# Will this change to a Trainium2 kernel pass its check?

The kernel runs 3 model parts in a row (qwen306, citri, f5) on the 8 cores of one Trainium2 chip. It is written with Tile and Bass and kept as a source tree under src/, which a build step joins into one file. The check builds it, runs it in the instruction-level simulator with the race detector on, and compares the outputs with a reference. The source before the change passes.

## The change

~~~diff
--- a/src/citri/gate.py
+++ b/src/citri/gate.py
@@ -11,7 +11,7 @@
     with Section(k, f"citri_gate{b}") as s:
         total = m = s.dve(nc.vector.tensor_reduce(out=t["pool"][:], in_=t["parts"][:].rearrange("p r f -> p f r"), axis=AX.X, op=ALU.add))
         s.sp.need(m)
-        k.stream.pump(s, fill)
+        k.stream.pump(s, fill, gentle=True)
         s.dve.need(m)
         m = s.dve(nc.vector.scalar_tensor_tensor(out=t["pool16"][:], in0=t["pool"][:], scalar=1.0 / POSITIONS, in1=c.span(f"b_down{b}"), op0=ALU.mult, op1=ALU.add))
         half = s.dve(nc.vector.tensor_scalar(out=t["lsh"][:, b, :], in0=c.span(f"ls{b}"), scalar1=0.5, scalar2=None, op0=ALU.mult))
--- a/src/citri/mix.py
+++ b/src/citri/mix.py
@@ -28,7 +28,7 @@
             warm(k, s, WARM["halo"], 4)
             s.pe.need(own)
             s.sp.need(own)
-            k.stream.pump(s, fill)
+            k.stream.pump(s, fill, gentle=True)
         u = []
         for i in range(CT):
             acc = part3(ar.bank(i // 3))[:, i % 3, :]
--- a/src/common/attend.py
+++ b/src/common/attend.py
@@ -49,16 +49,10 @@
         s.act.need(self.mixed[t])
         self.out[t] = self.collect(t, acc)
     def behind(self, t, h):
-        if h == 0:
-            if 0 <= t - 1 < len(self.keys):
-                self.normalize(t - 1)
-            if 0 <= t - 2 < len(self.keys):
-                self.bring(t - 2)
-        else:
-            if 0 <= t - 1 < len(self.keys):
-                self.turn(t - 1)
-            if 0 <= t - 2 < len(self.keys):
-                self.values(t - 2)
+        if t > 0:
+            self.turn(t - 1) if h else self.normalize(t - 1)
+        if t > 1:
+            self.values(t - 2) if h else self.bring(t - 2)
     def run(self):
         n = len(self.keys)
         for u in range(2 * n):
@@ -68,9 +62,12 @@
             self.softmax(u)
             self.behind(u // 2, u % 2)
             yield u
-        for t in (n, n + 1):
-            for h in range(2):
-                self.behind(t, h)
+        self.normalize(n - 1)
+        self.bring(n - 2)
+        self.values(n - 2)
+        self.turn(n - 1)
+        self.bring(n - 1)
+        self.values(n - 1)
         ar, last = self.k.arena, n - 1
         self.s.ends_at(self.turned[last], self.prob, self.k.consts.ident)
         self.s.ends_at(self.mixed[last], self.probT, self.v)
--- a/src/common/stream.py
+++ b/src/common/stream.py
@@ -1,6 +1,7 @@
 from src.common.arena import BF16, P, RING
 from src.common.order import Section
 SEMS = 12
+PIECE = 1024
 class Item:
     def __init__(self, name, cols, parts):
         self.name, self.cols, self.parts = name, cols, parts
@@ -9,7 +10,8 @@
     def __init__(self, kit):
         self.kit = kit
         self.sems = [kit.tc.alloc_semaphore(f"ring{i}") for i in range(SEMS)]
-        self.items, self.order, self.issued, self.head = {}, [], 0, 0
+        self.pair = [kit.tc.alloc_semaphore(f"piece{i}") for i in range(2)]
+        self.items, self.order, self.issued, self.head, self.flight, self.count = {}, [], 0, 0, [], 0
     def plan(self, loads):
         for name, cols, parts in loads:
             self.items[name] = item = Item(name, cols, parts)
@@ -22,10 +24,10 @@
     def overwritten(self, item):
         end = item.at + 2 * item.cols
         return [o for o in self.order[: self.order.index(item)] if o.at < end and item.at < o.at + 2 * o.cols]
-    def fill(self, last, *after):
+    def fill(self, last, gentle=False):
         with Section(self.kit, f"stream_{last}") as s:
-            self.pump(s, last)
-    def pump(self, s, last, engines=()):
+            self.pump(s, last, gentle=gentle)
+    def pump(self, s, last, engines=(), gentle=False):
         while self.issued < len(self.order):
             item = self.order[self.issued]
             self.issued += 1
@@ -33,12 +35,35 @@
                 assert before.freed, f"{item.name} would overwrite {before.name}, still in use"
                 if before.freed[0] is s:
                     s.sp.need(before.freed[1])
-            for j, (view, src) in enumerate(item.parts):
-                item.mark = s.dma(item.sem, view(item.t), src, engines[j] if engines else None)
             item.section = s
-            s.ends_at(item.mark, item.t)
+            if gentle:
+                self.pieces(s, item)
+            else:
+                for j, (view, src) in enumerate(item.parts):
+                    item.mark = s.dma(item.sem, view(item.t), src, engines[j] if engines else None)
+                s.ends_at(item.mark, item.t)
             if item.name == last:
-                return item
+                break
+        self.settle(s, 0)
+        return item
+    def pieces(self, s, item):
+        for view, src in item.parts:
+            dst = view(item.t)
+            n = dst.shape[1]
+            step = max(1, PIECE // dst.shape[-1]) if len(dst.shape) == 3 else n
+            for c in range(0, n, step):
+                self.settle(s, 1)
+                cut = slice(c, min(c + step, n))
+                self.flight.append([s.dma(self.pair[self.count % 2], dst[:, cut], src[:, cut]), None])
+                self.count += 1
+        self.flight[-1][1] = item
+    def settle(self, s, most):
+        while len(self.flight) > most:
+            mark, item = self.flight.pop(0)
+            s.sp.need(mark)
+            if item:
+                item.mark = s.sp(self.kit.nc.sync.nop())
+                s.ends_at(item.mark, item.t)
     def use(self, s, name):
         item = self.items[name]
         assert item.section is not None, f"{name} is not loaded yet"
--- a/src/f5/attention.py
+++ b/src/f5/attention.py
@@ -17,7 +17,7 @@
         nc.scalar.preload_act_table(ACT.Exp)
         s.ends_at(marks[0], f["hS"])
         s.ends_at(marks[-1], f["xb"], k.t["y1T"], f["mb"], f["nrm"], f["mod"], f["mod1"])
-def qkv(k, s, fill):
+def qkv(k, s):
     nc, f, c, ar = k.nc, k.f, k.consts, k.arena
     item, loaded = k.stream.use(s, "fqkv")
     warm(k, s, WARM["gather"], 7)
@@ -28,9 +28,6 @@
         for kk in range(KT):
             m = nc.tensor.matmul(ar.bank(j), w[:, kk, 128 * j : 128 * j + 128], f["hA"][:, :, kk, :], start=kk == 0, stop=kk == KT - 1)
         last = s.pe(m)
-        if j == 0:
-            s.sp.need(last)
-            k.stream.pump(s, fill)
         s.act.need(last)
         biased.append(s.act(nc.scalar.activation(f["qb"][:, j, :], ar.bank(j), ACT.Identity, bias=bias, scale=scale)))
     out = []
@@ -54,10 +51,10 @@
     s.ends_at(v, f["qb"])
     s.ends_at(out[1], f["t1"], f["t2"], f["turn"], f["cosT"], f["sinT"], f["bk8"], c.cols[2])
     return out[1], v
-def attention(k, fill):
+def attention(k):
     nc, f = k.nc, k.f
     with Section(k, "f5_attention") as s:
-        ready = qkv(k, s, fill)
+        ready = qkv(k, s)
         def scores(u, acc):
             i, h = u // 2, 64 * (u % 2)
             s.pe.need(*ready)
--- a/src/qwen306/attention.py
+++ b/src/qwen306/attention.py
@@ -1,7 +1,8 @@
 from src.common.attend import Attention
 from src.common.order import Section
-from src.qwen306.config import A_TILES, B_TILES, TILES
+from src.qwen306.config import A_TILES, B_TILES
 from src.qwen306.qkv import STEPS, Qkv
+ORDER = (0, 1, 2, 3, 7, 6, 5, 4)
 EARLY = 4
 def place_of(q, i):
     if i in A_TILES:
@@ -14,26 +15,26 @@
     with Section(k, "qwen_attention") as s:
         x = Qkv(k, s)
         def scores(u, acc):
-            i, h = u // 2, u % 2
+            i, h = ORDER[u // 2], u % 2
             n = 128 * (i + 1)
             for c0 in range(0, n, 512):
                 c1 = min(c0 + 512, n)
                 nc.tensor.matmul(acc[:, c0:c1], q["qkT"][:, h, 128 * i : 128 * i + 128], q["qkT"][:, 2, c0:c1], start=True, stop=c1 < n)
             return nc.tensor.matmul(acc[:, n - 128 : n], c.ident[:], c.mask[:], start=False, stop=True)
         def collect(t, acc):
-            dst, ns = place_of(q, t)
+            dst, ns = place_of(q, ORDER[t])
             return s.act(nc.scalar.copy(dst, acc.rearrange("p (h s t) -> p s h t", h=2, s=ns)))
         def room(u):
-            keys = x.ev_r[u // 2]
+            keys = x.ev_r[ORDER[u // 2]]
             if u < 2 * EARLY:
                 return ar.bank(7 * (u % 2)), (keys, a.exp.get(u - 2), x.ev_t[7])
             return ar.psum[u % 2], (keys, a.exp.get(u - 2), a.exp.get(u - 3), x.ev_r[7], x.ev_q[7])
-        a = Attention(k, s, [i + 1 for i in range(TILES)], q, 64, scores, collect, room, lambda u: u < 2 * EARLY or 7 in x.ev_r)
+        a = Attention(k, s, [i + 1 for i in ORDER], q, 64, scores, collect, room, lambda u: u < 2 * EARLY or 7 in x.ev_r)
         units = a.run()
         for t in range(STEPS):
-            x.step(t)
             if t >= STEPS - EARLY:
                 next(units), next(units)
+            x.step(t)
         for _ in units:
             pass
         x.close()
--- a/src/qwen306/qkv.py
+++ b/src/qwen306/qkv.py
@@ -3,7 +3,7 @@
 from src.qwen306.plan import QKV
 ALU, ACT = mybir.AluOpType, mybir.ActivationFunctionType
 STEPS = TILES + 5
-TURN_X, TURN_HEADS, PROJECT = 0, 1, 2
+TURN_X, TURN_HEADS, PROJECT = (0, 7), 1, (2, 3)
 class Qkv:
     def __init__(self, k, s):
         self.k, self.s, st = k, s, k.q["stat"]
@@ -12,10 +12,10 @@
         self.item, _ = k.stream.use(s, "wqkv")
         self.pe_t, self.ev_t, self.pe_q, self.ev_q, self.roped, self.pe_r, self.ev_r, self.rstd, self.sums, self.ee = ({} for _ in range(10))
     def step(self, t):
+        if t < TILES:
+            self.turn_x(t)
         if t == 1:
             self.scale_weights()
-        if t < TILES:
-            self.turn_x(t)
         if t == 3:
             self.rope_tables()
         if 3 <= t < TILES + 3:
@@ -26,8 +26,8 @@
             self.turn_heads(t - 5)
     def turn_x(self, i):
         nc, q, s = self.k.nc, self.k.q, self.s
-        bank = self.k.arena.bank16(TURN_X)
-        s.pe.need(self.ev_t.get(i - 1))
+        bank = self.k.arena.bank16(TURN_X[i % 2])
+        s.pe.need(self.ev_t.get(i - 2))
         for kk in range(KT):
             m = nc.tensor.transpose(bank[:, 128 * kk : 128 * kk + 128], q[f"xin{i}"][:, kk::8], self.k.consts.ident[:])
         self.pe_t[i] = s.pe(m)
@@ -62,7 +62,7 @@
         s.ends_at(self.tables, q["gain"], q["cos"], q["sin"])
     def project(self, i):
         nc, q, s = self.k.nc, self.k.q, self.s
-        acc = self.k.arena.bank(PROJECT + i % 2)
+        acc = self.k.arena.bank(PROJECT[i % 2])
         s.pe.need(self.scaled, self.ev_t[i], self.ev_q.get(i - 2))
         for name, at, n in QKV:
             s.pe.need(self.scaled_v if name == "v" else None)
--- a/src/schedule.py
+++ b/src/schedule.py
@@ -42,13 +42,13 @@
         halo.edges(k)
         halo.gather(k, x)
 def citri(k):
-    mix(k, 0, "cdown12")
-    citri_gate.gate(k, 0, "fup1")
+    mix(k, 0, "fwo0")
+    citri_gate.gate(k, 0, "fup3")
     qmlp.collect(k)
     qmlp.store(k)
     mix(k, 1, None)
     modulation(k)
-    citri_gate.gate(k, 1, "fup3")
+    citri_gate.gate(k, 1, "fdown3")
 def f5(k):
     f = k.f
     with exchange(k, f["hA"][:]) as x:
@@ -56,7 +56,7 @@
         x.all_gather(f["hA"][:].rearrange("p r k t -> p r (k t)"), f["hS"][:].rearrange("p k t -> p (k t)"), "R p f -> S p R f")
     citri_gate.turn_out(k)
     with exchange(k, f["mA"][:]) as x:
-        f5_attention.attention(k, "fdown3")
+        f5_attention.attention(k)
         x.all_to_all([(f["mA"][:], f["mS"][:])], "R p S t -> S p R t")
     citri_gate.store(k)
     with exchange(k, f["y2all"][:], stream="out") as x:
~~~

## Review

The change alters the stream pump, the attention driver, bank 7 in `turn_x` and the schedule's fill names. The first question is what the whole of src/common/stream.py looks like before the change, and which waits and marks the old pump gave.

~~~text
$ cat -n src/common/stream.py | sed -n '1,70p'
1	from src.common.arena import BF16, P, RING
2	from src.common.order import Section
3	SEMS = 12
4	class Item:
5	    def __init__(self, name, cols, parts):
6	        self.name, self.cols, self.parts = name, cols, parts
7	        self.at = self.t = self.sem = self.mark = self.section = self.freed = None
8	class Stream:
9	    def __init__(self, kit):
10	        self.kit = kit
11	        self.sems = [kit.tc.alloc_semaphore(f"ring{i}") for i in range(SEMS)]
12	        self.items, self.order, self.issued, self.head = {}, [], 0, 0
13	    def plan(self, loads):
14	        for name, cols, parts in loads:
15	            self.items[name] = item = Item(name, cols, parts)
16	            if self.head + 2 * cols > RING:
17	                self.head = 0
18	            item.at, item.sem = self.head, self.sems[len(self.order) % SEMS]
19	            item.t = self.kit.arena.at(f"w_{name}", [P, cols], BF16, item.at)
20	            self.head += (2 * cols + 31) // 32 * 32
21	            self.order.append(item)
22	    def overwritten(self, item):
23	        end = item.at + 2 * item.cols
24	        return [o for o in self.order[: self.order.index(item)] if o.at < end and item.at < o.at + 2 * o.cols]
25	    def fill(self, last, *after):
26	        with Section(self.kit, f"stream_{last}") as s:
27	            self.pump(s, last)
28	    def pump(self, s, last, engines=()):
29	        while self.issued < len(self.order):
30	            item = self.order[self.issued]
31	            self.issued += 1
32	            for before in self.overwritten(item):
33	                assert before.freed, f"{item.name} would overwrite {before.name}, still in use"
34	                if before.freed[0] is s:
35	                    s.sp.need(before.freed[1])
36	            for j, (view, src) in enumerate(item.parts):
37	                item.mark = s.dma(item.sem, view(item.t), src, engines[j] if engines else None)
38	            item.section = s
39	            s.ends_at(item.mark, item.t)
40	            if item.name == last:
41	                return item
42	    def use(self, s, name):
43	        item = self.items[name]
44	        assert item.section is not None, f"{name} is not loaded yet"
45	        return item, (item.mark if item.section is s else None)
46	    def free(self, s, name, mark):
47	        self.items[name].freed = (s, mark)
48	        s.ends_at(mark, self.items[name].t)
~~~

The old pump issues each part on the item's ring semaphore, one of 12 given out in turn, with an assertion that every overwritten item is already freed, and ends at the last part's mark. The next question is how Section orders need, dma, sp and ends_at, and which engine carries a DMA by default.

~~~text
$ cat -n src/common/order.py | sed -n '1,80p'
1	from typing import NamedTuple
2	class Mark(NamedTuple):
3	    lane: object
4	    n: int
5	class Lane:
6	    def __init__(self, engine, sem):
7	        self.engine, self.sem, self.n, self.seen = engine, sem, 0, {}
8	    def __call__(self, inst):
9	        inst.then_inc(self.sem, 1)
10	        self.n += 1
11	        return Mark(self, self.n)
12	    def need(self, *marks):
13	        for m in marks:
14	            if m is not None and self.seen.get(m.lane, 0) < m.n:
15	                self.engine.wait_ge(m.lane.sem, m.n)
16	                self.seen[m.lane] = m.n
17	class Section:
18	    def __init__(self, kit, name):
19	        self.kit, self.name, nc = kit, name, kit.nc
20	        self.pe = Lane(nc.tensor, kit.sems["pe"])
21	        self.act = Lane(nc.scalar, kit.sems["act"])
22	        self.dve = Lane(nc.vector, kit.sems["dve"])
23	        self.pool = Lane(nc.gpsimd, kit.sems["pool"])
24	        self.sp = Lane(nc.sync, kit.sems["sp"])
25	        self.dmas, self.ends, self.done = {}, {}, {}
26	    def __enter__(self):
27	        self.guard = self.kit.tc.tile_critical(name=self.name, done=self.done)
28	        self.guard.__enter__()
29	        return self
30	    def dma(self, sem, out, in_, engine=None):
31	        lane = self.dmas.setdefault(id(sem), Lane(None, sem))
32	        (engine or self.kit.nc.sync).dma_start(out=out, in_=in_).then_inc(sem, 16)
33	        lane.n += 16
34	        return Mark(lane, lane.n)
35	    def ends_at(self, mark, *tensors):
36	        for t in tensors:
37	            self.ends[id(t)] = (t, mark)
38	    def __exit__(self, *exc):
39	        if exc[0] is None:
40	            for t, mark in self.ends.values():
41	                self.done.setdefault((mark.lane.sem, mark.n), []).append(t[:])
42	            for lane in (self.pe, self.act, self.dve, self.pool, self.sp, *self.dmas.values()):
43	                if lane.n:
44	                    self.done.setdefault((lane.sem, lane.n), [])
45	        return self.guard.__exit__(*exc)
~~~

Section gives each lane a count from zero, and passes Tile a done table of semaphore and count per tensor. The next question is in which order the schedule opens its sections, and which stream names each fill uses.

~~~text
$ cat -n src/schedule.py | sed -n '1,80p'
1	from src.citri import gate as citri_gate
2	from src.citri import halo
3	from src.citri import plan as cplan
4	from src.citri.mix import mix
5	from src.common.arena import KEEP
6	from src.common.exchange import exchange
7	from src.f5 import attention as f5_attention
8	from src.f5 import mlp as f5_mlp
9	from src.f5 import plan as fplan
10	from src.f5.setup import modulation
11	from src.qwen306 import mlp as qmlp
12	from src.qwen306 import plan as qplan
13	from src.qwen306.attention import attention
14	from src.qwen306.oproj import own_x
15	from src.qwen306.start import start, turn_vectors, vectors
16	def plans(k):
17	    k.q, k.t, k.f = k.arena.plan(qplan.TABLE, "q"), k.arena.plan(cplan.TABLE, "c"), k.arena.plan(fplan.TABLE, "f") | k.arena.plan(fplan.KEPT, "f", KEEP)
18	    for loads in (qplan.loads, cplan.loads, fplan.loads):
19	        k.stream.plan(loads(k.ins))
20	def run(k):
21	    plans(k)
22	    qwen(k)
23	    citri(k)
24	    f5(k)
25	def qwen(k):
26	    q = k.q
27	    start(k)
28	    own_x(k)
29	    k.stream.fill("cup01")
30	    vectors(k)
31	    halves = [tuple(q[n][:, h].rearrange("p r h t -> p r (h t)") for n in ("mixA", "mixS")) for h in range(2)]
32	    with exchange(k, q["mixA"][:]) as x:
33	        attention(k)
34	        k.stream.fill("cup02")
35	        x.all_to_all(halves, "R p S f -> S p R f")
36	    turn_vectors(k)
37	    qmlp.own_pass(k)
38	    k.stream.fill("cse0")
39	    qmlp.partner_pass(k)
40	    with exchange(k, k.t["eA"][:]) as x:
41	        qmlp.finish(k)
42	        halo.edges(k)
43	        halo.gather(k, x)
44	def citri(k):
45	    mix(k, 0, "cdown12")
46	    citri_gate.gate(k, 0, "fup1")
47	    qmlp.collect(k)
48	    qmlp.store(k)
49	    mix(k, 1, None)
50	    modulation(k)
51	    citri_gate.gate(k, 1, "fup3")
52	def f5(k):
53	    f = k.f
54	    with exchange(k, f["hA"][:]) as x:
55	        f5_attention.enter(k)
56	        x.all_gather(f["hA"][:].rearrange("p r k t -> p r (k t)"), f["hS"][:].rearrange("p k t -> p (k t)"), "R p f -> S p R f")
57	    citri_gate.turn_out(k)
58	    with exchange(k, f["mA"][:]) as x:
59	        f5_attention.attention(k, "fdown3")
60	        x.all_to_all([(f["mA"][:], f["mS"][:])], "R p S t -> S p R t")
61	    citri_gate.store(k)
62	    with exchange(k, f["y2all"][:], stream="out") as x:
63	        f5_mlp.mlp(k)
64	        x.to_zero(f["y2all"][:], f["y2n"][:])
65	    f5_mlp.store(k)
~~~

The question here is where in src/ the stream is planned, pumped, used, filled and freed, so that the order of loads and frees can be set against the new fill names.

~~~text
$ grep -rnE 'stream\.|pump\(|\.fill\(|\.plan\(|\.freed|\.mark\b' src
src/citri/mix.py:31:            k.stream.pump(s, fill)
src/citri/mix.py:72:            item, loaded = k.stream.use(s, f"cup{b}{g}")
src/citri/mix.py:93:        downs = [k.stream.use(s, f"cdown{b}{j}") for j in range(3)]
src/citri/mix.py:111:            k.stream.free(s, f"cup{b}{j}", gelu[j])
src/citri/mix.py:112:            k.stream.free(s, f"cdown{b}{j}", last)
src/citri/gate.py:14:        k.stream.pump(s, fill)
src/citri/gate.py:18:        w, _ = k.stream.use(s, f"cse{b}")
src/citri/gate.py:45:        k.stream.free(s, f"cse{b}", last)
src/schedule.py:17:    k.q, k.t, k.f = k.arena.plan(qplan.TABLE, "q"), k.arena.plan(cplan.TABLE, "c"), k.arena.plan(fplan.TABLE, "f") | k.arena.plan(fplan.KEPT, "f", KEEP)
src/schedule.py:19:        k.stream.plan(loads(k.ins))
src/schedule.py:29:    k.stream.fill("cup01")
src/schedule.py:34:        k.stream.fill("cup02")
src/schedule.py:38:    k.stream.fill("cse0")
src/qwen306/start.py:14:        k.stream.pump(s, "wqkv", (nc.sync, nc.scalar, nc.scalar))
src/qwen306/start.py:35:    k.stream.fill("wo3")
src/qwen306/mlp.py:17:            item, loaded = k.stream.use(s, f"{w}{j}")
src/qwen306/mlp.py:27:                k.stream.free(s, f"{w}{j}", done[-1])
src/qwen306/mlp.py:39:    item = [k.stream.use(s, f"down{j}") for j in range(GROUPS)]
src/qwen306/mlp.py:76:            s.ends_at(last, q["hidP"], *(k.stream.items[f"down{j}"].t for j in range(GROUPS)))
src/qwen306/mlp.py:89:            k.stream.free(s, f"down{j}", last)
src/qwen306/qkv.py:12:        self.item, _ = k.stream.use(s, "wqkv")
src/qwen306/qkv.py:112:        self.k.stream.free(s, "wqkv", self.pe_q[7])
src/qwen306/oproj.py:22:    need = [k.stream.use(s, f"wo{j}") for j in range(4)]
src/qwen306/oproj.py:48:        k.stream.free(s, f"wo{j}", heads)
src/common/stream.py:7:        self.at = self.t = self.sem = self.mark = self.section = self.freed = None
src/common/stream.py:27:            self.pump(s, last)
src/common/stream.py:28:    def pump(self, s, last, engines=()):
src/common/stream.py:33:                assert before.freed, f"{item.name} would overwrite {before.name}, still in use"
src/common/stream.py:34:                if before.freed[0] is s:
src/common/stream.py:35:                    s.sp.need(before.freed[1])
src/common/stream.py:37:                item.mark = s.dma(item.sem, view(item.t), src, engines[j] if engines else None)
src/common/stream.py:39:            s.ends_at(item.mark, item.t)
src/common/stream.py:45:        return item, (item.mark if item.section is s else None)
src/common/stream.py:47:        self.items[name].freed = (s, mark)
src/f5/mlp.py:12:        wo = [k.stream.use(s, f"fwo{j}") for j in range(2)]
src/f5/mlp.py:29:            k.stream.free(s, f"fwo{j}", last)
src/f5/mlp.py:39:                item, loaded = k.stream.use(s, f"fup{2 * g + i // 4}")
src/f5/mlp.py:51:        downs = [k.stream.use(s, f"fdown{j}") for j in range(4)]
src/f5/mlp.py:68:            k.stream.free(s, f"fup{j}", up)
src/f5/mlp.py:69:            k.stream.free(s, f"fdown{j}", last)
(45 lines in all)
~~~

The schedule shows fills cup01, cup02 and cse0, then mix and gate fills; the grep cut five lines of its list. The next question is how large RING is, where bank, bank16 and psum lie, and how the KEEP region and other regions are placed.

~~~text
$ cat -n src/common/arena.py | sed -n '1,80p'
1	from concourse import mybir
2	BF16, F32 = mybir.dt.bfloat16, mybir.dt.float32
3	P = 128
4	RING = 126 * 1024
5	KEEP = RING
6	WORK = KEEP + 8192
7	TOTAL = 207 * 1024
8	class Arena:
9	    def __init__(self, nc, stack):
10	        self.nc = nc
11	        self.base = (nc.sbuf_base + 31) // 32 * 32
12	        stack.enter_context(nc.sbuf_tensor("arena", [P, TOTAL], mybir.dt.uint8))
13	        self.placed = {}
14	        self.warm = self.at("warm", [P, 512], BF16, KEEP + 4480)
15	        self.psum = [nc.alloc_psum_tensor(f"pair{i}", [P, 1024], F32) for i in range(4)]
16	    def at(self, name, shape, dtype, offset):
17	        size = 4 if dtype == F32 else 2
18	        for n in shape[1:]:
19	            size *= n
20	        assert offset + size <= TOTAL, (name, offset, size)
21	        t = self.nc.alloc_sbuf_tensor_at(name, list(shape), dtype, offset=self.base + offset)
22	        self.placed[name] = t
23	        return t
24	    def plan(self, table, prefix, base=WORK):
25	        return {n: self.at(f"{prefix}_{n}", shape, dtype, base + off) for n, (off, shape, dtype) in table.items()}
26	    def bank(self, i):
27	        return self.psum[i // 2][:, (i % 2) * 512 : (i % 2 + 1) * 512]
28	    def bank16(self, i):
29	        return self.bank(i).bitcast(BF16)
~~~

The question here is which loads the f5 plan lists, with columns, views and sources, because fwo0, fup3 and fdown3 are the new fill names that reach into this list.

~~~text
$ cat -n src/f5/plan.py | sed -n '1,80p'
1	from src.common.arena import BF16, F32, P
2	KEPT = {
3	    "turn": (5504, [P, P], BF16),
4	    "cosT": (6144, [P, 512], BF16),
5	    "sinT": (7168, [P, 512], BF16),
6	}
7	TABLE = {
8	    "cnat": (74240, [P, 2, 4, 32], BF16),
9	    "c32": (66048, [32, 2, 512], BF16),
10	    "spread": (68096, [32, P], BF16),
11	    "th": (58880, [P, 8], F32),
12	    "sc16": (58912, [P, 8], BF16),
13	    "modS": (58944, [P, 6], F32),
14	    "mod": (58976, [P, 48], F32),
15	    "mod1": (59168, [P, 16], F32),
16	    "mb": (59232, [P, 16], F32),
17	    "bk8": (59296, [P, 1], F32),
18	    "rs": (59328, [P, 1], F32),
19	    "xb": (0, [P, 8, 64], F32),
20	    "cen": (2048, [P, 8, 64], F32),
21	    "nrm": (4096, [P, 8, 64], F32),
22	    "sq": (6144, [P, 8, 64], BF16),
23	    "hS": (7168, [P, 8, 64], BF16),
24	    "hA": (8192, [P, 8, 8, 64], BF16),
25	    "qb": (16384, [P, 3, 512], BF16),
26	    "t1": (59392, [P, 2, 512], BF16),
27	    "t2": (61440, [P, 2, 512], BF16),
28	    "qkT": (63488, [P, 2, 512], BF16),
29	    "V": (65536, [P, 4, 128], BF16),
30	    "diag": (66560, [P, 64], F32),
31	    "dg": (70912, [P, 64], F32),
32	    "prob": (40960, [P, 2, 2, 512], BF16),
33	    "probT": (45056, [P, 2, 1024], BF16),
34	    "stat": (49152, [P, 32], F32),
35	    "mS": (49280, [P, 8, 64], BF16),
36	    "mA": (50304, [P, 8, 64], BF16),
37	    "x2": (51328, [P, 8, 64], F32),
38	    "h2": (66816, [P, 8, 64], BF16),
39	    "hid": (67840, [P, 16, 64], BF16),
40	    "y2T": (69888, [P, 8, 64], BF16),
41	    "x16": (71168, [P, 8, 64], BF16),
42	    "y2n": (19456, [P, 512], BF16),
43	    "y2all": (24416, [P, 8, 512], BF16),
44	}
45	def loads(ins):
46	    def cut(k, a=0, b=None):
47	        return lambda t: t[:].rearrange("p (k n) -> p k n", k=k)[:, :, a:b]
48	    def rows(w):
49	        return w.rearrange("(k p) n -> p k n", p=P)
50	    out = [(f"fmod{j}", 3072, [(cut(8), rows(ins["f5_w_mod"][:, 384 * j : 384 * (j + 1)]))]) for j in range(2)]
51	    out.append(("fqkv", 3072, [(cut(8, 128 * j, 128 * (j + 1)), rows(ins[f"f5_w_{n}"])) for j, n in enumerate("qkv")]))
52	    out += [(f"fwo{j}", 4096, [(cut(4), rows(ins["f5_w_o"][512 * j : 512 * (j + 1), :]))]) for j in range(2)]
53	    out += [(f"fup{j}", 4096, [(cut(8), rows(ins["f5_w_up"][:, 512 * j : 512 * (j + 1)]))]) for j in range(4)]
54	    out += [(f"fdown{j}", 4096, [(cut(4), rows(ins["f5_w_down"][512 * j : 512 * (j + 1), :]))]) for j in range(4)]
55	    return out
~~~

The question here is which loads the Qwen plan lists, with columns, because ring offsets start from its items.

~~~text
$ cat -n src/qwen306/plan.py | sed -n '1,80p'
1	from src.common.arena import BF16, F32, P
2	from src.qwen306.config import GROUPS
3	QKV = (("q", 0, 256), ("k", 256, 128), ("v", 384, 128))
4	TABLE = {
5	    **{f"xin{i}": (2048 * i, [P, 1024], BF16) for i in range(8)},
6	    "xT": (66048, [P, 4, 8, 128], BF16),
7	    "ropeA": (20480, [P, 8, 2, 128], BF16),
8	    "ropeB": (24576, [P, 8, 2, 128], BF16),
9	    "cos": (32768, [P, 8, 64], BF16),
10	    "sin": (33792, [P, 8, 64], BF16),
11	    "gain": (35840, [P, 256], BF16),
12	    "ga16": (36352, [P, 8], BF16),
13	    "ga": (36384, [P, 8], F32),
14	    "qk": (36864, [P, 2, 384], BF16),
15	    "t1": (38400, [P, 2, 384], BF16),
16	    "t2": (39936, [P, 2, 384], BF16),
17	    "rop": (41472, [P, 2, 384], BF16),
18	    "junkx": (43008, [P, 1024], BF16),
19	    "junk": (28672, [P, 2, 384], BF16),
20	    "stat": (45056, [P, 128], F32),
21	    "qkT": (45568, [P, 3, 1024], BF16),
22	    "V": (51712, [P, 8, 128], BF16),
23	    "prob": (0, [P, 2, 2, 1024], BF16),
24	    "probT": (8192, [P, 2, 2048], BF16),
25	    "mixS": (53760, [P, 2, 8, 2, 64], BF16),
26	    "mixA": (57856, [P, 2, 8, 2, 64], BF16),
27	    "xo": (61952, [P, 1024], BF16),
28	    "xoT": (64000, [P, 8, 128], BF16),
29	    "x2T": (0, [P, 8, 128], F32),
30	    "sqT": (16384, [P, 8, 128], BF16),
31	    "h2T": (18432, [P, 8, 128], BF16),
32	    "hidO": (20480, [P, 12, 128], BF16),
33	    "hidP": (23552, [P, 12, 128], BF16),
34	    "h2P": (8576, [P, 8, 128], BF16),
35	    "h2S": (14720, [P, 8, 128], BF16),
36	    "partS": (10624, [P, 8, 128], F32),
37	    "partR": (70144, [P, 8, 128], F32),
38	    "sil": (26624, [P, 2, 512], F32),
39	    "rb": (30720, [P, 128], F32),
40	    "y0T": (31232, [P, 8, 128], BF16),
41	    "y0n": (33280, [P, 1024], BF16),
42	    "y0all": (36864, [P, 8, 1024], BF16),
43	}
44	def loads(ins):
45	    def cut(k):
46	        return lambda t: t[:].rearrange("p (k n) -> p k n", k=k)
47	    def rows(w):
48	        return w.rearrange("(k p) n -> p k n", p=P)
49	    block = lambda at, n: lambda t: t[:, 8 * at : 8 * (at + n)].rearrange("p (k n) -> p k n", k=8)
50	    out = [("wqkv", 4096, [(block(at, n), ins[f"qwen306_w_{w}"].rearrange("(p k) n -> p k n", k=8)) for w, at, n in QKV])]
51	    for j in range(4):
52	        out.append((f"wo{j}", 4096, [(cut(4), rows(ins["qwen306_w_o"][512 * j : 512 * (j + 1), :]))]))
53	    for j in range(GROUPS):
54	        for w in ("gate", "up"):
55	            out.append((f"{w}{j}", 4096, [(cut(8), rows(ins[f"qwen306_w_{w}"][:, 512 * j : 512 * (j + 1)]))]))
56	    for j in range(GROUPS):
57	        out.append((f"down{j}", 4096, [(cut(4), rows(ins["qwen306_w_down"][512 * j : 512 * (j + 1), :]))]))
58	    return out
~~~

The plans show f5 items with one part of eight or four row groups, and fqkv with three sliced views. The next question is how Attention places scores, turns and values in PSUM and which waits each takes.

~~~text
$ cat -n src/common/attend.py | sed -n '1,80p'
1	from src.common.softmax import RowStats, exp_rows, normalize
2	class Attention:
3	    def __init__(self, k, s, keys, tensors, stats, scores, collect, room=None, ahead=lambda u: True):
4	        self.k, self.s, self.keys = k, s, keys
5	        self.prob, self.probT, self.v, self.stat = (tensors[n] for n in ("prob", "probT", "V", "stat"))
6	        self.emit, self.collect, self.room, self.ahead = scores, collect, room or self.pairs, ahead
7	        self.rows = RowStats(self.stat[:, stats:], 2 * len(keys))
8	        self.score, self.exp, self.norm, self.turned, self.back, self.mixed, self.out, self.acc = ({} for _ in range(8))
9	    def p(self, u):
10	        return self.prob[:, u // 2 % 2, u % 2, 0 : 128 * self.keys[u // 2]]
11	    def pairs(self, u):
12	        return self.k.arena.psum[u % 2], (self.exp.get(u - 2),)
13	    def scores(self, u):
14	        self.acc[u], ready = self.room(u)
15	        self.s.pe.need(*ready)
16	        self.score[u] = self.s.pe(self.emit(u, self.acc[u]))
17	    def softmax(self, u):
18	        acc = self.acc[u][:, 0 : 128 * self.keys[u // 2]]
19	        self.exp[u] = exp_rows(self.k, self.s, self.rows, u, acc, self.p(u), self.score[u], self.turned.get(u // 2 - 2))
20	    def normalize(self, t):
21	        self.norm[t] = normalize(self.k, self.s, self.rows, 2 * t, [self.p(2 * t), self.p(2 * t + 1)], [self.exp[2 * t], self.exp[2 * t + 1]])
22	    def turn(self, t):
23	        s, chunks = self.s, []
24	        s.pe.need(self.norm[t])
25	        for b in range(0, self.keys[t], 4):
26	            bank = self.k.arena.bank16(4 + b // 4)
27	            s.pe.need(*(self.back[o][b // 4] for o in (t - 1, t - 2) if o in self.back and len(self.back[o]) > b // 4))
28	            for kt in range(b, min(b + 4, self.keys[t])):
29	                for h in range(2):
30	                    at = 256 * (kt - b) + 128 * h
31	                    m = self.k.nc.tensor.transpose(bank[:, at : at + 128], self.prob[:, t % 2, h, 128 * kt : 128 * kt + 128], self.k.consts.ident[:])
32	            chunks.append(s.pe(m))
33	        self.turned[t], self.chunks = chunks[-1], chunks
34	    def bring(self, t):
35	        nc, s, self.back[t] = self.k.nc, self.s, []
36	        for b in range(0, self.keys[t], 4):
37	            on_dve = b == 0 and (t % 2 == 1 or self.keys[t] > 6)
38	            mover = s.dve if on_dve else s.act
39	            mover.need(self.chunks[b // 4], self.mixed.get(t - 2))
40	            end = min(b + 4, self.keys[t])
41	            dst, src = self.probT[:, t % 2, 256 * b : 256 * end], self.k.arena.bank16(4 + b // 4)[:, 0 : 256 * (end - b)]
42	            self.back[t].append(mover(nc.vector.tensor_copy(dst, src) if on_dve else nc.scalar.copy(dst, src)))
43	    def values(self, t):
44	        s, acc = self.s, self.k.arena.bank(6)[:, 0:256]
45	        s.pe.need(*self.back[t], self.out.get(t - 1))
46	        for kt in range(self.keys[t]):
47	            m = self.k.nc.tensor.matmul(acc, self.v[:, kt, :], self.probT[:, t % 2, 256 * kt : 256 * kt + 256], start=kt == 0, stop=kt == self.keys[t] - 1)
48	        self.mixed[t] = s.pe(m)
49	        s.act.need(self.mixed[t])
50	        self.out[t] = self.collect(t, acc)
51	    def behind(self, t, h):
52	        if h == 0:
53	            if 0 <= t - 1 < len(self.keys):
54	                self.normalize(t - 1)
55	            if 0 <= t - 2 < len(self.keys):
56	                self.bring(t - 2)
57	        else:
58	            if 0 <= t - 1 < len(self.keys):
59	                self.turn(t - 1)
60	            if 0 <= t - 2 < len(self.keys):
61	                self.values(t - 2)
62	    def run(self):
63	        n = len(self.keys)
64	        for u in range(2 * n):
65	            for v in (u, u + 1):
66	                if v < 2 * n and v not in self.score and (v == u or self.ahead(v)):
67	                    self.scores(v)
68	            self.softmax(u)
69	            self.behind(u // 2, u % 2)
70	            yield u
71	        for t in (n, n + 1):
72	            for h in range(2):
73	                self.behind(t, h)
74	        ar, last = self.k.arena, n - 1
75	        self.s.ends_at(self.turned[last], self.prob, self.k.consts.ident)
76	        self.s.ends_at(self.mixed[last], self.probT, self.v)
77	        self.s.ends_at(self.norm[last], self.stat)
78	        self.s.ends_at(self.exp[2 * n - 1], ar.psum[0], ar.psum[1])
79	        self.s.ends_at(self.mixed[last], ar.psum[2])
80	        self.s.ends_at(self.out[last], ar.psum[3])
~~~

The question here is where the Qwen projection steps read xin tiles, write PSUM banks 0 to 7 and wait, because the first units now come before step 9 and bank 7 becomes a turn bank.

~~~text
$ cat -n src/qwen306/qkv.py | sed -n '1,80p'
1	from concourse import mybir
2	from src.qwen306.config import D, EPS, HEAD, KT, SCALE, TILES
3	from src.qwen306.plan import QKV
4	ALU, ACT = mybir.AluOpType, mybir.ActivationFunctionType
5	STEPS = TILES + 5
6	TURN_X, TURN_HEADS, PROJECT = 0, 1, 2
7	class Qkv:
8	    def __init__(self, k, s):
9	        self.k, self.s, st = k, s, k.q["stat"]
10	        self.ssx, self.ex, self.rx, self.eex = (st[:, 8 * i : 8 * i + 8] for i in range(4))
11	        self.ssh = st[:, 32:56].rearrange("p (i h) -> p i h", h=3)
12	        self.item, _ = k.stream.use(s, "wqkv")
13	        self.pe_t, self.ev_t, self.pe_q, self.ev_q, self.roped, self.pe_r, self.ev_r, self.rstd, self.sums, self.ee = ({} for _ in range(10))
14	    def step(self, t):
15	        if t == 1:
16	            self.scale_weights()
17	        if t < TILES:
18	            self.turn_x(t)
19	        if t == 3:
20	            self.rope_tables()
21	        if 3 <= t < TILES + 3:
22	            self.project(t - 3)
23	        if 4 <= t < TILES + 4:
24	            self.norm(t - 4)
25	        if t >= 5:
26	            self.turn_heads(t - 5)
27	    def turn_x(self, i):
28	        nc, q, s = self.k.nc, self.k.q, self.s
29	        bank = self.k.arena.bank16(TURN_X)
30	        s.pe.need(self.ev_t.get(i - 1))
31	        for kk in range(KT):
32	            m = nc.tensor.transpose(bank[:, 128 * kk : 128 * kk + 128], q[f"xin{i}"][:, kk::8], self.k.consts.ident[:])
33	        self.pe_t[i] = s.pe(m)
34	        s.dve.need(self.pe_t[i], self.pe_q.get(i - 4))
35	        self.ev_t[i] = s.dve(nc.vector.tensor_copy(q["xT"][:, i % 4].rearrange("p k n -> p (k n)"), bank))
36	        s.act.need(self.rstd.get(i - 1))
37	        a = s.act(nc.scalar.activation(q["junkx"][:], q[f"xin{i}"][:], ACT.Square, accum_out=self.ssx[:, i : i + 1]))
38	        col = lambda ap: ap[:, i : i + 1]
39	        s.pool.need(a)
40	        a = s.pool(nc.gpsimd.tensor_scalar(out=col(self.ex), in0=col(self.ssx), scalar1=1.0 / D, scalar2=EPS, op0=ALU.mult, op1=ALU.add))
41	        s.pool.need(a)
42	        self.ee[i] = s.pool(nc.gpsimd.tensor_scalar(out=col(self.eex), in0=col(self.ex), scalar1=EPS, scalar2=None, op0=ALU.mult))
43	        self.rstd[i] = s.pool(nc.gpsimd.tensor_tensor(out=col(self.rx), in0=col(self.ex), in1=self.k.consts.minus_half[:], op=ALU.pow))
44	    def scale_weights(self):
45	        nc, q, s = self.k.nc, self.k.q, self.s
46	        for name, at, n in QKV:
47	            for kk in range(KT):
48	                w, g = self.item.t[:, 8 * at + n * kk : 8 * at + n * kk + n], q["ga"][:, kk : kk + 1]
49	                if name == "v":
50	                    self.scaled_v = s.act(nc.scalar.activation(w, w, ACT.Copy, scale=g))
51	                else:
52	                    self.scaled = s.dve(nc.vector.tensor_scalar(out=w, in0=w, scalar1=g, scalar2=None, op0=ALU.mult))
53	        s.ends_at(self.scaled, q["ga"])
54	    def rope_tables(self):
55	        nc, q, s = self.k.nc, self.k.q, self.s
56	        for kind in range(2):
57	            wide = lambda e: q["gain"][:, 128 * kind + e : 128 * kind + e + 64].unsqueeze(1).to_broadcast([128, 8, 64])
58	            for e in (0, 64):
59	                nc.vector.tensor_tensor(out=q["ropeA"][:, :, kind, e : e + 64], in0=q["cos"][:], in1=wide(e), op=ALU.mult)
60	            nc.vector.scalar_tensor_tensor(out=q["ropeB"][:, :, kind, 0:64], in0=q["sin"][:], scalar=-1.0, in1=wide(64), op0=ALU.mult, op1=ALU.mult)
61	            self.tables = s.dve(nc.vector.tensor_tensor(out=q["ropeB"][:, :, kind, 64:128], in0=q["sin"][:], in1=wide(0), op=ALU.mult))
62	        s.ends_at(self.tables, q["gain"], q["cos"], q["sin"])
63	    def project(self, i):
64	        nc, q, s = self.k.nc, self.k.q, self.s
65	        acc = self.k.arena.bank(PROJECT + i % 2)
66	        s.pe.need(self.scaled, self.ev_t[i], self.ev_q.get(i - 2))
67	        for name, at, n in QKV:
68	            s.pe.need(self.scaled_v if name == "v" else None)
69	            for kk in range(KT):
70	                m = nc.tensor.matmul(acc[:, at : at + n], q["xT"][:, i % 4, kk, :], self.item.t[:, 8 * at + n * kk : 8 * at + n * kk + n], start=kk == 0, stop=kk == KT - 1)
71	        self.pe_q[i] = s.pe(m)
72	        s.act.need(self.pe_q[i], self.roped.get(i - 2), self.ev_q.get(i - 2))
73	        s.act(nc.scalar.copy(q["qk"][:, i % 2, :], acc[:, 0:384]))
74	        for h in range(3):
75	            self.sums[i] = s.act(nc.scalar.activation(q["junk"][:, i % 2, 128 * h : 128 * h + 128], acc[:, 128 * h : 128 * h + 128], ACT.Square, accum_out=self.ssh[:, i, h : h + 1]))
76	        s.act.need(self.rstd[i])
77	        self.ev_q[i] = s.act(nc.scalar.activation(q["V"][:, i, :], acc[:, 384:512], ACT.Identity, scale=self.rx[:, i : i + 1]))
78	    def norm(self, i):
79	        nc, q, s = self.k.nc, self.k.q, self.s
80	        s.dve.need(self.sums[i], self.ee[i])
~~~

The diff shows units waiting ev_r, ev_t 7 and earlier exp marks, and turn_x with banks 0 and 7 in turn, the reuse of each guarded by ev_t i-2. Among the hazards now are reuse of bank 7, V read early, ring overlaps and the two piece semaphores. The question here is in which order the citri plan appends cup, cdown and cse items.

~~~text
$ cat -n src/citri/plan.py | sed -n '1,50p'
1	from src.citri.config import EDGE
2	from src.common.arena import BF16, F32, P
3	TABLE = {
4	    "dg0": (53760, [P, 30, 128], BF16),
5	    "dg1": (61440, [P, 30, 128], BF16),
6	    "xc0": (4096, [P, 6, 96], BF16),
7	    "xc1": (5248, [P, 6, 96], BF16),
8	    "eS": (6400, [P, 2, EDGE], BF16),
9	    "eA": (6624, [P, 18, EDGE], BF16),
10	    "uf": (8576, [P, 6, 92], F32),
11	    "cen": (10784, [P, 6, 92], F32),
12	    "sq": (12992, [P, 6, 92], BF16),
13	    "nrm": (14112, [P, 6, 92], F32),
14	    "h": (70144, [P, 6, 92], BF16),
15	    "hid": (71264, [P, 12, 92], BF16),
16	    "yb": (16384, [P, 6, 92], F32),
17	    "x1": (18592, [P, 6, 92], F32),
18	    "sums": (20800, [P, 3, 12], F32),
19	    "sums16": (20960, [P, 12], BF16),
20	    "part": (20992, [P, 6], F32),
21	    "parts": (21024, [P, 8, 6], F32),
22	    "pool": (21216, [P, 6], F32),
23	    "pool16": (21248, [P, 6], BF16),
24	    "z16": (21280, [P, 1], BF16),
25	    "gate": (21312, [P, 6], F32),
26	    "lsh": (21344, [P, 2, 6], F32),
27	    "rs": (21408, [P, 1], F32),
28	    "diag": (21440, [P, 92], F32),
29	    "y1T": (21824, [P, 6, 88], BF16),
30	    "y1n": (22880, [P, 768], BF16),
31	    "y1all": (24416, [P, 8, 768], BF16),
32	}
33	def loads(ins):
34	    def cut(k):
35	        return lambda t: t[:, 0:3072].rearrange("p (k n) -> p k n", k=k)
36	    def rows(w):
37	        return w.rearrange("(k p) n -> p k n", p=P)
38	    out = []
39	    for b in (0, 1):
40	        for j in range(3):
41	            out.append((f"cup{b}{j}", 3072, [(cut(6), rows(ins[f"citri_w_up{b}"][:, 512 * j : 512 * (j + 1)]))]))
42	        for j in range(3):
43	            out.append((f"cdown{b}{j}", 3072, [(cut(4), rows(ins[f"citri_w_down{b}"][512 * j : 512 * (j + 1), :]))]))
44	        out.append((f"cse{b}", 1344, [
45	            (lambda t: t[:, 0:576].rearrange("p (k n) -> p k n", k=6), rows(ins[f"citri_w_sq{b}"])),
46	            (lambda t: t[0:96, 576:1344], ins[f"citri_w_ex{b}"][:, :]),
47	        ]))
48	    return out
~~~

The citri list settles the citri part of the ring order. The question here is how the kit sets up the semaphore table with the name sp, which sections in src take SP marks or waits, and which GROUPS value the Qwen config gives.

~~~text
$ grep -rnE '"sp"|s\.sp\b|\bsp\.need|psum\[3\]|^(HID|TOK|D|GROUPS|TILES)\b|def warm|\.sems' src
src/citri/mix.py:30:            s.sp.need(own)
src/citri/mix.py:119:        s.ends_at(part, t["part"], t["sums"], t["sums16"], ar.psum[3])
src/citri/config.py:2:HID, HT = 1536, 12
src/citri/gate.py:13:        s.sp.need(m)
src/citri/gate.py:46:        s.ends_at(ex, ar.psum[3])
src/qwen306/config.py:1:D, TOK, HEAD, HID = 1024, 1024, 128, 3072 // 2
src/qwen306/config.py:2:TILES = TOK // 128
src/qwen306/config.py:6:GROUPS = HID // 512
src/qwen306/start.py:34:        s.ends_at(g, k.arena.psum[3])
src/qwen306/mlp.py:91:        s.ends_at(half[-1], q["x2T"], ar.psum[3])
src/common/warm.py:1:def warm(k, s, n, bank):
src/common/kit.py:5:LANES = ("pe", "act", "dve", "pool", "sp")
src/common/kit.py:10:        self.sems = {n: tc.alloc_semaphore(f"lane_{n}") for n in LANES}
src/common/stream.py:11:        self.sems = [kit.tc.alloc_semaphore(f"ring{i}") for i in range(SEMS)]
src/common/stream.py:18:            item.at, item.sem = self.head, self.sems[len(self.order) % SEMS]
src/common/stream.py:35:                    s.sp.need(before.freed[1])
src/common/order.py:20:        self.pe = Lane(nc.tensor, kit.sems["pe"])
src/common/order.py:21:        self.act = Lane(nc.scalar, kit.sems["act"])
src/common/order.py:22:        self.dve = Lane(nc.vector, kit.sems["dve"])
src/common/order.py:23:        self.pool = Lane(nc.gpsimd, kit.sems["pool"])
src/common/order.py:24:        self.sp = Lane(nc.sync, kit.sems["sp"])
src/common/exchange.py:11:        self.k, self.cc, self.sem = k, cc, cc.sems[0]
src/common/attend.py:80:        self.s.ends_at(self.out[last], ar.psum[3])
src/f5/config.py:1:D, KT = 1024, 8
src/f5/config.py:4:HID, HT = 2048, 16
src/f5/mlp.py:74:        s.ends_at(out, f["y2n"], f["y2T"], ar.psum[3], ar.psum[2], ar.psum[0], c.ident)
src/f5/setup.py:32:    s.ends_at(m, f["spread"], f["cnat"], f["c32"], f["cosT"], f["sinT"], ar.psum[3], c.ident)
src/f5/setup.py:60:        s.ends_at(m, f["modS"], f["th"], f["sc16"], f["bk8"], c.cols[2], ar.psum[3])
src/f5/attention.py:32:            s.sp.need(last)
~~~

The question here is at which marks the Qwen mlp frees gate, up and down items, and whether these marks cover the last read, because fwo0 now loads over up2 and down0 in mix 0.

~~~text
$ cat -n src/qwen306/mlp.py | sed -n '10,89p'
10	    return ap.rearrange("p k n -> p (k n)")
11	def gate_up(k, s, h, hid, ready, second):
12	    nc, q, ar = k.nc, k.q, k.arena
13	    silu, prod = [], []
14	    for j in range(GROUPS):
15	        done = []
16	        for w, pair in (("gate", 0), ("up", 1)):
17	            item, loaded = k.stream.use(s, f"{w}{j}")
18	            wt = item.t[:].rearrange("p (k n) -> p k n", k=KT)
19	            s.pe.need(loaded, *([silu[j - 2], prod[j - 2]] if j > 1 else []))
20	            bank = ar.bank(2 * pair + j % 2)
21	            for i in range(4):
22	                for kk in range(KT):
23	                    s.pe.need(ready[kk])
24	                    m = nc.tensor.matmul(bank[:, 128 * i : 128 * i + 128], wt[:, kk, 128 * i : 128 * i + 128], h[:, kk, :], start=kk == 0, stop=kk == KT - 1)
25	            done.append(s.pe(m))
26	            if second:
27	                k.stream.free(s, f"{w}{j}", done[-1])
28	            else:
29	                s.ends_at(done[-1], item.t)
30	        s.act.need(done[0], prod[j - 2] if j > 1 else None)
31	        silu.append(s.act(nc.scalar.activation(q["sil"][:, j % 2, :], ar.bank(j % 2), ACT.Silu)))
32	        s.dve.need(done[1], silu[j])
33	        prod.append(s.dve(nc.vector.tensor_tensor(out=flat(hid[:, 4 * j : 4 * j + 4, :]), in0=ar.bank(2 + j % 2), in1=q["sil"][:, j % 2, :], op=ALU.mult)))
34	        diagonals(k, s, int(second), j)
35	    s.ends_at(prod[-1], q["sil"], ar.psum[0], ar.psum[1])
36	    return done[-1], prod
37	def down(k, s, hid, ready, pair, each):
38	    nc, ar = k.nc, k.arena
39	    item = [k.stream.use(s, f"down{j}") for j in range(GROUPS)]
40	    for m8 in range(KT):
41	        bank = ar.bank(2 * pair + m8 // 4)[:, 128 * (m8 % 4) : 128 * (m8 % 4) + 128]
42	        for kk in range(HT):
43	            s.pe.need(item[kk // 4][1], ready[kk // 4])
44	            w = item[kk // 4][0].t[:].rearrange("p (k n) -> p k n", k=4)[:, kk % 4, 128 * m8 : 128 * m8 + 128]
45	            m = nc.tensor.matmul(bank, w, hid[:, kk, :], start=kk == 0, stop=kk == HT - 1)
46	        if m8 % 4 == 3:
47	            last = s.pe(m)
48	            each(m8 // 4, last)
49	    return last
50	def own_pass(k):
51	    nc, q, ar = k.nc, k.q, k.arena
52	    with exchange(k, q["h2P"][:]) as x:
53	        with Section(k, "qwen_own") as s:
54	            h = oproj(k, s)
55	            s.ends_at(h[-1], ar.psum[2])
56	            for b in (0, 4):
57	                s.act.need(h[b + 3])
58	                m = s.act(nc.scalar.copy(flat(q["h2S"][:, b : b + 4, :]), flat(q["h2T"][:, b : b + 4, :])))
59	            s.ends_at(m, q["h2S"])
60	            last, prod = gate_up(k, s, q["h2T"], q["hidO"], h, False)
61	            s.ends_at(last, q["h2T"])
62	            s.ends_at(prod[-1], q["hidO"])
63	            blank_edges(k, s)
64	        x.to_partner(q["h2P"][:], q["h2S"][:])
65	def partner_pass(k):
66	    nc, q, ar = k.nc, k.q, k.arena
67	    with exchange(k, q["partR"][:]) as x:
68	        with Section(k, "qwen_partner") as s:
69	            last, prod = gate_up(k, s, q["h2P"], q["hidP"], [None] * KT, True)
70	            s.ends_at(last, q["h2P"])
71	            out = []
72	            def keep(b, mark):
73	                s.act.need(mark)
74	                out.append(s.act(nc.scalar.copy(flat(q["partS"][:, 4 * b : 4 * b + 4, :]), ar.bank(4 + b))))
75	            last = down(k, s, q["hidP"], prod, 2, keep)
76	            s.ends_at(last, q["hidP"], *(k.stream.items[f"down{j}"].t for j in range(GROUPS)))
77	            s.ends_at(out[-1], q["partS"], ar.psum[2])
78	        x.to_partner(q["partR"][:], q["partS"][:])
79	def finish(k):
80	    nc, q, c, ar = k.nc, k.q, k.consts, k.arena
81	    with Section(k, "qwen_down") as s:
82	        half = []
83	        def add_x(b, mark):
84	            s.dve.need(mark)
85	            part = flat(q["x2T"][:, 4 * b : 4 * b + 4, :])
86	            half.append(s.dve(nc.vector.tensor_tensor(out=part, in0=ar.bank(6 + b), in1=part, op=ALU.add)))
87	        last = down(k, s, q["hidO"], [None] * GROUPS, 3, add_x)
88	        for j in range(GROUPS):
89	            k.stream.free(s, f"down{j}", last)
~~~

The mlp frees items at their last PE reads or later. The lowering of the nop stays open. The question for the check is whether the changed kernel passes.

## Verdict

1. Ring. GROUPS is 3, so 14 Qwen items end at 14 x 8192 = 114688; cup02 wraps to 0. fwo0 (85248 to 93440) lies over up2 and down0, freed in mlp.py before mix 0. fup3 (0 to 8192) lies over cup02 and cdown00, freed by mix 0. The fdown items (8192 to 40960) lie over items freed by mix 0, gate 0 and mix 1. Assertions hold; listed marks order the rest.
2. Piece semaphores. Ring semaphores per item marked completion before. Now settle(s, 1) waits for piece i-2 before piece i reuses its semaphore, so one increment is pending. The SP nop follows the wait for the last piece and marks the item.
3. Banks 0 and 7. turn_x waits ev_t[i-2], the same bank's last copy. Early scores wait ev_t[7].
4. Early units. At t=9 heads 0 to 3 exist. values(0) and values(1) follow project(7), which waited ev_q[5]. From u=8, ev_r[7] and ev_q[7] are waited for.
5. ORDER 7, 6, 5, 4: collect, keys and back lengths follow it; the tail keeps its marks.
6. The largest risk is the nop's lowering, open but likely harmless.

Forecast: passes.

## The check

~~~text
tile_stack_qwen306_citri_f5.py: 30 modules, 1554 lines
Relative error of output 0 in the simulator: 2.984e-03
Relative error of output 1 in the simulator: 3.466e-03
Relative error of output 2 in the simulator: 4.301e-03
1 passed
~~~

## What the pass rests on

The check printed 1 passed, so the answer of a pass holds, though it does not show why. The next question is where the library raises SemaphoreRace and which condition on DMA increments it names, as the two piece semaphores depend on settle(s, 1) in src/common/stream.py.

~~~text
$ grep -rnE 'SemaphoreRace|[Ss]emaphore race' lib/concourse
(library or docs, not printed)
~~~

The question here is how the lines of pieces and settle stand in the changed stream.py.

~~~text
$ cat -n src/common/stream.py | sed -n '28,68p'
28	        with Section(self.kit, f"stream_{last}") as s:
29	            self.pump(s, last, gentle=gentle)
30	    def pump(self, s, last, engines=(), gentle=False):
31	        while self.issued < len(self.order):
32	            item = self.order[self.issued]
33	            self.issued += 1
34	            for before in self.overwritten(item):
35	                assert before.freed, f"{item.name} would overwrite {before.name}, still in use"
36	                if before.freed[0] is s:
37	                    s.sp.need(before.freed[1])
38	            item.section = s
39	            if gentle:
40	                self.pieces(s, item)
41	            else:
42	                for j, (view, src) in enumerate(item.parts):
43	                    item.mark = s.dma(item.sem, view(item.t), src, engines[j] if engines else None)
44	                s.ends_at(item.mark, item.t)
45	            if item.name == last:
46	                break
47	        self.settle(s, 0)
48	        return item
49	    def pieces(self, s, item):
50	        for view, src in item.parts:
51	            dst = view(item.t)
52	            n = dst.shape[1]
53	            step = max(1, PIECE // dst.shape[-1]) if len(dst.shape) == 3 else n
54	            for c in range(0, n, step):
55	                self.settle(s, 1)
56	                cut = slice(c, min(c + step, n))
57	                self.flight.append([s.dma(self.pair[self.count % 2], dst[:, cut], src[:, cut]), None])
58	                self.count += 1
59	        self.flight[-1][1] = item
60	    def settle(self, s, most):
61	        while len(self.flight) > most:
62	            mark, item = self.flight.pop(0)
63	            s.sp.need(mark)
64	            if item:
65	                item.mark = s.sp(self.kit.nc.sync.nop())
66	                s.ends_at(item.mark, item.t)
67	    def use(self, s, name):
68	        item = self.items[name]
~~~

The grep pointed to race_detector.pyi line 42 and race_detector.py line 11, which name SemaphoreRace but show no condition for it; stream.py line 55 holds the wait once. The question is whether one more piece in flight is refused as a semaphore race.

Line 55 of src/common/stream.py, settle(s, 1), leaves at most one piece in flight before the next starts, so piece i-2, the previous user of the same of two semaphores, has been waited for. With settle(s, 2), pieces i-2 and i can both be in flight on one semaphore. The wait of SP for piece i-2 can then be met by increments of 16 that come partly from piece i. The kernel should fail in the simulator with a semaphore race on a piece semaphore.

~~~diff
--- a/src/common/stream.py
+++ b/src/common/stream.py
@@ -52,7 +52,7 @@
             n = dst.shape[1]
             step = max(1, PIECE // dst.shape[-1]) if len(dst.shape) == 3 else n
             for c in range(0, n, step):
-                self.settle(s, 1)
+                self.settle(s, 2)
                 cut = slice(c, min(c + step, n))
                 self.flight.append([s.dma(self.pair[self.count % 2], dst[:, cut], src[:, cut]), None])
                 self.count += 1
~~~

The build should succeed and the simulator should stop with SemaphoreRace on piece0 or piece1, likely at a wait of SP in the section citri_mix0, because two DMAs may increment one semaphore while SP waits for the first.

~~~text
tile_stack_qwen306_citri_f5.py: 30 modules, 1554 lines
E   concourse.bass_interp.WorkerRaceCondition: Worker process crashed during simulation: 1 (exit code 1), 2 (exit code 1), 3 (exit code 1), 4 (exit code 1), 5 (exit code 1), 6 (exit code 1), 7 (exit code 1), 8 (exit code 1)
E   Worker 1 raised bass_rust.SemaphoreRace: SP (I-3446) waits for semaphore $133 piece0 >= 16, which can be met by SP (I-3442) (incremented it to 16) and also by SP (I-3444) (incremented it to 32): on hardware the wait may pass after either.
E   (The other workers' errors are in this exception's `raised`, and on stderr.)
1 failed
~~~

## Why

In the changed src/common/stream.py, `pieces` starts DMAs alternately on the semaphores piece0 and piece1, and `settle(s, 1)` makes SP wait for piece i-2 before piece i starts on the same semaphore. The changed kernel passed. With `settle(s, 2)` in that one line, worker 1 raised SemaphoreRace: SP's wait for piece0 >= 16 could be met by I-3442 or by I-3444, which incremented it to 32. The runs do not isolate the other edits, among them the fill names, bank 7 in `turn_x`, the earlier attention units, the tile ORDER and the sync nop that marks each item. In these runs, the wait that failed had a later DMA on its semaphore already started; with that later DMA held back until the wait had passed, the check passed.

Read before the verdict: src/common/stream.py:1-70, src/common/order.py:1-80, src/schedule.py:1-80, src/common/arena.py:1-80, src/f5/plan.py:1-80, src/qwen306/plan.py:1-80, src/common/attend.py:1-80, src/qwen306/qkv.py:1-80, src/citri/plan.py:1-50, src/qwen306/mlp.py:10-89.
